# Will this change to a Trainium2 kernel pass its check?

The kernel runs 3 model parts in a row (tinystar, lstm, stablelm) on the 8 cores of one Trainium2 chip. It is written with Tile and Bass and kept as a source tree under src/, which a build step joins into one file. The check builds it, runs it in the instruction-level simulator with the race detector on, and compares the outputs with a reference. The source before the change passes.

## The change

~~~diff
--- a/src/lstm/plan.py
+++ b/src/lstm/plan.py
@@ -12,13 +12,13 @@
         Region("l.c0raw", 128 * 2, "begin", "begin"),
         Region("l.cell", c.SEQS * 4, "begin", "end"),
         Region("l.xown", 2 * c.X_BLOCKS * c.CHUNK * 2, "hand", "hand"),
-        Region("l.x0", x, "t1.up", "early"),
-        Region("l.x1", x, "t1.up", "values"),
-        Region("l.trail", c.KB * c.ROWS * 2, "t1.up", "end"),
+        Region("l.x0", x, "t1.up0", "early"),
+        Region("l.x1", x, "t1.up0", "values"),
+        Region("l.trail", c.KB * c.ROWS * 2, "t1.up0", "end"),
         Region("l.slice", 2 * c.SLOTS * c.CHUNK * 2, "hand", "end"),
         Region("l.mine", 128 * 2, "hand", "early"),
         Region("l.part", 5 * 128 * 2, "values", "end"),
-        Region("l.wos", c.KB * 128 * 2, "t1.down2", "end"),
+        Region("l.wos", c.KB * 128 * 2, "t1.down5", "end"),
         Region("l.bos", 128 * 2, "begin", "end"),
     ]
 
--- a/src/schedule.py
+++ b/src/schedule.py
@@ -15,7 +15,10 @@
 from src.stablelm.layer import StableLm
 from src.tinystar import plan as tinystar_plan
 from src.tinystar.layer import TinyStar
-STAGES = ["begin", "t0.att", "t0.up", "t0.down", "t1.att", "t1.up", "t1.down", "t1.down2", "hand", "early", "qkv", "scores", "values", "end"]
+STAGES = ["begin"]
+for _l in range(2):
+    STAGES += [f"t{_l}.att"] + [f"t{_l}.{_part}{_i}" for _part in ("up", "down") for _i in range(6)]
+STAGES += ["hand", "early", "qkv", "scores", "values", "end"]
 STATE = 7.5
 def regions():
     return consts.regions() + tinystar_plan.regions() + lstm_plan.regions() + stablelm_plan.regions()
@@ -51,10 +54,9 @@
     stream.issue(stable.keys.loads("t1.att"))
     tiny.attend(1)
     env.exchange.open(lstm.shared() + stable.shared() + homes, 16)
-    stream.issue(stable.keys.loads("t1.up"))
-    tiny.mlp(1, meanwhile=lambda: stable.keys.turn(15))
-    stream.issue(stable.keys.loads("t1.down"))
-    stream.issue(stable.keys.loads("t1.down2"))
+    tiny.mlp(1, meanwhile=lambda: stable.keys.turn(12))
+    stream.issue(stable.keys.loads("t1.down0"))
+    stream.issue(stable.w.qkv_loads())
     stream.issue(lstm.weight_slice())
 def steps(env, tiny, lstm, stable, y0, y1, outs):
     nc, rows = env.nc, tiny.result()
@@ -114,10 +116,9 @@
         stable.open()
         env.stream.hold(there)
         env.stream.issue(lstm.x_slice())
-        env.stream.issue(stable.w.qkv_loads())
         env.stream.trickle()
         env.stream.issue(stable.value_loads("hand"))
-        stable.keys.turn(8)
+        stable.keys.turn(10)
         weave.add(0, recurrence())
         weave.run()
         env.stream.pump(1e9)
--- a/src/stablelm/config.py
+++ b/src/stablelm/config.py
@@ -9,6 +9,7 @@
 RES = 4
 PIECES = 16
 PER = SEQS // PIECES
-KEYS_BY = (("t1.att", 6), ("t1.up", 8), ("t1.down", 12), ("t1.down2", 16))
+KEYS_BY = (("t1.att", 6), ("t1.up1", 9), ("t1.up3", 12), ("t1.up5", 15), ("t1.down0", 16))
 VALUES_BY = (("hand", 3), ("scores", 12), ("values", 16))
+WEIGHTS_FROM = ("t1.down1", "t1.down2", "t1.down3", "t1.down4")
 
--- a/src/stablelm/plan.py
+++ b/src/stablelm/plan.py
@@ -8,7 +8,7 @@
         Region("s.stack", 128 * 2, "begin", "begin"),
         Region("s.cols", 32 * 4, "begin", "qkv"),
         Region("s.turn", 2 * c.TURN * 4, "begin", "qkv"),
-        Region("s.x", c.HALF * 2, "t1.up", "end"),
+        Region("s.x", c.HALF * 2, "t1.up0", "end"),
         Region("s.hat", c.HALF * 2, "qkv", "qkv"),
         Region("s.h", c.KB * c.SEQS * 2, "qkv", "qkv"),
         Region("s.qk", 2 * c.SHARD * 4, "qkv", "qkv"),
@@ -26,11 +26,11 @@
         Region("s.half", c.HEADS * c.SEQS * 4, "values", "values"),
         Region("s.odd", c.HEADS * c.SEQS * 4, "values", "values"),
         Region("s.mix", 2 * c.SEQS * 2, "values", "values"),
-        Region("s.all", 16 * c.SEQS * 2, "t1.up", "end"),
-        Region("s.ys", 8 * c.SHARD * 2, "t1.up", "end"),
+        Region("s.all", 16 * c.SEQS * 2, "t1.up0", "end"),
+        Region("s.ys", 8 * c.SHARD * 2, "t1.up0", "end"),
         Region("s.res", c.SHARD * 2, "qkv", "end"),
     ]
-    out += [Region(f"s.wqkv{q}", c.KB // 4 * 3 * c.SHARD * 2, "t1.down", "qkv") for q in range(4)]
+    out += [Region(f"s.wqkv{q}", c.KB // 4 * 3 * c.SHARD * 2, c.WEIGHTS_FROM[q], "qkv") for q in range(4)]
     since = lambda table, i: next(stage for stage, n in table if i < n)
     out += [Region(f"s.k{i}", piece, since(c.KEYS_BY, max(i - 1, 0)), "scores") for i in range(c.PIECES + 1)]
     out += [Region(f"s.v{i}", piece, since(c.VALUES_BY, i), "values") for i in range(c.PIECES)]
--- a/src/tinystar/config.py
+++ b/src/tinystar/config.py
@@ -9,6 +9,7 @@
 HB = HIDDEN // P
 PIECES = 6
 DOWN_BLOCKS = HB // PIECES
+UP_COLS = DOWN_BLOCKS * P
 GROUP = 4
 GROUPS = HEADS // GROUP
 MASK_ROW, PEAK_ROW = 64, 96
--- a/src/tinystar/load.py
+++ b/src/tinystar/load.py
@@ -56,9 +56,9 @@
         yield self.o, [(self.o[:], blocks(w("w_o")), 3)]
     def up_loads(self):
         for i in range(c.PIECES):
-            t = self.env.arena.tile(f"t.wup{self.l}.{i}", [P, c.HIDDEN], BF16)
+            t = self.env.arena.tile(f"t.wup{self.l}.{i}", [P, c.KB, c.UP_COLS], BF16)
             self.up.append(t)
-            yield t, [(t[:], self.source("w_up")[i * P : (i + 1) * P, :], 2)]
+            yield t, [(t[:], blocks(self.source("w_up")[:, i * c.UP_COLS : (i + 1) * c.UP_COLS]), 2)]
     def down_loads(self):
         n = c.DOWN_BLOCKS * P
         for i in range(len(self.down), c.PIECES):
--- a/src/tinystar/mlp.py
+++ b/src/tinystar/mlp.py
@@ -3,12 +3,11 @@
 from src.tinystar import config as c
 BANKS = (2, 3, 4, 5)
 SUMS = ((0, slice(0, 512)), (1, slice(512, c.WIDTH)))
-EARLY = c.PIECES // 2
 class Mlp:
     def __init__(self, env):
         self.env = env
         self.ring = Ring(env, "up")
-        self.half, self.sums, self.added = (env.tc.alloc_semaphore(f"mlp_{n}") for n in ("half", "sums", "added"))
+        self.piece, self.sums, self.added = (env.tc.alloc_semaphore(f"mlp_{n}") for n in ("piece", "sums", "added"))
     def run(self, w, h, hid, x):
         env, nc = self.env, self.env.nc
         banks = [env.arena.bank(b, [P, P], F32, "up") for b in BANKS]
@@ -16,11 +15,13 @@
         with Section(env) as section:
             self.ring.open(section, banks, c.HB)
             self.up(w, h, hid)
-            section.finished(self.ring.full, c.HB, [h, *w.up])
+            for i in range(c.PIECES):
+                section.finished(self.ring.full, (i + 1) * c.DOWN_BLOCKS, [w.up[i]])
+                section.finished(self.piece, i + 1, [w.down[i]])
+            section.finished(self.ring.full, c.HB, [h])
             section.finished(self.ring.free, c.HB, [*banks, *env.biases.cols[1:]])
             self.down(w, hid, accs)
-            section.finished(self.half, 1, w.down[:EARLY])
-            section.finished(self.sums, 2, [hid, *w.down[EARLY:], env.biases.rows, env.consts.ones])
+            section.finished(self.sums, 2, [hid, env.biases.rows, env.consts.ones])
             for n, (acc, cols) in enumerate(accs):
                 nc.vector.wait_ge(self.sums, n + 1)
                 nc.vector.tensor_add(x[:, cols], x[:, cols], acc[:]).then_inc(self.added, 1)
@@ -28,9 +29,9 @@
     def up(self, w, h, hid):
         nc, bias = self.env.nc, self.env.biases.col("b_up", w.l)
         for n in range(c.HB):
-            acc = self.ring.fill(n)
+            acc, at = self.ring.fill(n), n % c.DOWN_BLOCKS * P
             for k in range(c.KB):
-                last = nc.tensor.matmul(acc[:], lhsT=w.up[k][:, n * P : (n + 1) * P], rhs=h[:, k, :], start=k == 0, stop=k == c.KB - 1)
+                last = nc.tensor.matmul(acc[:], lhsT=w.up[n // c.DOWN_BLOCKS][:, k, at : at + P], rhs=h[:, k, :], start=k == 0, stop=k == c.KB - 1)
             self.ring.filled(last)
             self.ring.take(nc.scalar, n)
             self.ring.taken(nc.scalar.activation(hid[:, n, :], acc[:], ACT.Gelu_apprx_tanh, bias=bias[:, n : n + 1]))
@@ -38,19 +39,13 @@
         nc, (row, ones) = self.env.nc, self.env.biases.row("b_down", w.l)
         for acc, cols in accs:
             nc.tensor.matmul(acc[:], lhsT=ones, rhs=row[:, cols], start=True, stop=False)
-        middle = EARLY * c.DOWN_BLOCKS
-        order = [(b, half) for b in range(middle) for half in range(2)]
-        order += [(b, half) for half in range(2) for b in range(middle, c.HB)]
-        seen = 0
-        for b, half in order:
-            acc, cols = accs[half]
-            if b >= seen:
-                self.ring.wait_taken(nc.tensor, b)
-                seen = b + 1
-            rhs = w.down[b // c.DOWN_BLOCKS][:, b % c.DOWN_BLOCKS, cols]
-            mm = nc.tensor.matmul(acc[:], lhsT=hid[:, b, :], rhs=rhs, start=False, stop=b == c.HB - 1)
-            if (b, half) == (middle - 1, 1):
-                mm.then_inc(self.half, 1)
-            if b == c.HB - 1:
-                mm.then_inc(self.sums, 1)
+        for b in range(c.HB):
+            piece, at = w.down[b // c.DOWN_BLOCKS], b % c.DOWN_BLOCKS
+            self.ring.wait_taken(nc.tensor, b)
+            for acc, cols in accs:
+                mm = nc.tensor.matmul(acc[:], lhsT=hid[:, b, :], rhs=piece[:, at, cols], start=False, stop=b == c.HB - 1)
+                if b == c.HB - 1:
+                    mm.then_inc(self.sums, 1)
+            if at == c.DOWN_BLOCKS - 1:
+                nc.tensor.sem_inc(self.piece, 1) if b == c.HB - 1 else mm.then_inc(self.piece, 1)
 
--- a/src/tinystar/plan.py
+++ b/src/tinystar/plan.py
@@ -2,15 +2,15 @@
 from src.tinystar import config as c
 def regions():
     out = [
-        Region("t.x", c.WIDTH * 4, "begin", "t1.down2"),
+        Region("t.x", c.WIDTH * 4, "begin", "hand"),
         Region("t.xin", c.WIDTH * 2, "begin", "t0.att"),
-        Region("t.hat", c.WIDTH * 2, "begin", "t1.up"),
-        Region("t.h", c.WIDTH * 2, "begin", "t1.up"),
+        Region("t.hat", c.WIDTH * 2, "begin", "t1.up5"),
+        Region("t.h", c.WIDTH * 2, "begin", "t1.up5"),
         Region("t.q", c.HEADS * 128 * 2, "begin", "t1.att"),
         Region("t.own", 2 * 128 * 2, "begin", "t1.att"),
         Region("t.v", 10 * 128 * 2, "begin", "t1.att"),
         Region("t.mix", c.WIDTH * 2, "begin", "t1.att"),
-        Region("t.hid", c.HIDDEN * 2, "t0.up", "t1.down2"),
+        Region("t.hid", c.HIDDEN * 2, "t0.up0", "t1.down5"),
         Region("t.which", 16 * 64 * 4, "begin", "begin"),
         Region("t.inv0", 2048, "begin", "t1.att"),
         Region("t.inv1", 2048, "begin", "t1.att"),
@@ -18,25 +18,23 @@
         Region("t.kv", 8 * 128 * 2, "begin", "t1.att"),
         Region("t.raw0", 8 * 256 * 2, "begin", "t0.att"),
         Region("t.raw1", 8 * 256 * 2, "begin", "t1.att"),
-        Region("t.rows", c.LAYERS * c.WIDTH * 2, "begin", "t1.down2"),
-        Region("t.cols0", 128 * 4, "begin", "t1.down2"),
-        Region("t.cols1", 128 * 4, "begin", "t1.down2"),
+        Region("t.rows", c.LAYERS * c.WIDTH * 2, "begin", "t1.down5"),
+        Region("t.cols0", 128 * 4, "begin", "t1.down5"),
+        Region("t.cols1", 128 * 4, "begin", "t1.down5"),
         Region("t.stack0", 128 * 2, "begin", "begin"),
         Region("t.stack1", 128 * 2, "begin", "begin"),
         Region("t.out", c.WIDTH * 2, "hand", "end"),
     ]
     out += [Region(f"t.p{i}", 1024, "begin", "t1.att") for i in range(6)]
     att = [("begin", "t0.att"), ("begin", "t1.att")]
-    up = [("begin", "t0.up"), ("t0.up", "t1.up")]
-    down = [("begin", "t0.down"), ("t0.down", "t1.down2")]
+    up, down = ("begin", "t0.up0"), ("begin", "t0.down0")
     for l in range(c.LAYERS):
         out += [
             Region(f"t.wq{l}", c.KB * c.WIDTH * 2, *att[l]),
             Region(f"t.wkv{l}", c.KB * 2 * c.HEAD * 2, *att[l]),
             Region(f"t.wo{l}", c.KB * c.WIDTH * 2, *att[l]),
         ]
-        out += [Region(f"t.wup{l}.{i}", c.HIDDEN * 2, *up[l]) for i in range(c.PIECES)]
-        last = lambda i: "t1.down" if l and i < c.PIECES // 2 else down[l][1]
-        out += [Region(f"t.wdown{l}.{i}", c.DOWN_BLOCKS * c.WIDTH * 2, down[l][0], last(i)) for i in range(c.PIECES)]
+        out += [Region(f"t.wup{l}.{i}", c.KB * c.UP_COLS * 2, up[l], f"t{l}.up{i}") for i in range(c.PIECES)]
+        out += [Region(f"t.wdown{l}.{i}", c.DOWN_BLOCKS * c.WIDTH * 2, down[l], f"t{l}.down{i}") for i in range(c.PIECES)]
     return out
 
~~~

## Review

The diff splits the section.finished calls in src/tinystar/mlp.py by weight piece and adds the semaphore mlp_piece. Where are Section, finished and Ring defined, and which other lines of src use finished?

~~~text
$ grep -rnE 'class |def finished|\.finished\(|def (fill|filled|take|taken|wait_taken|open)\b' src
src/tinystar/layer.py:20:class TinyStar:
src/tinystar/mlp.py:7:class Mlp:
src/tinystar/mlp.py:19:            section.finished(self.ring.full, c.HB, [h, *w.up])
src/tinystar/mlp.py:20:            section.finished(self.ring.free, c.HB, [*banks, *env.biases.cols[1:]])
src/tinystar/mlp.py:22:            section.finished(self.half, 1, w.down[:EARLY])
src/tinystar/mlp.py:23:            section.finished(self.sums, 2, [hid, *w.down[EARLY:], env.biases.rows, env.consts.ones])
src/tinystar/mlp.py:27:            section.finished(self.added, 2, [x, *(acc for acc, _ in accs)])
src/tinystar/project.py:31:class Product:
src/tinystar/attend.py:18:class Attention:
src/tinystar/load.py:13:class Biases:
src/tinystar/load.py:43:class Weights:
src/common/arena.py:8:class Region:
src/common/arena.py:40:class Arena:
src/common/stream.py:4:class Stream:
src/common/weave.py:5:class Wait:
src/common/weave.py:8:class Lane:
src/common/weave.py:12:class Weave:
src/common/consts.py:12:class Consts:
src/common/env.py:2:class Env:
src/common/exchange.py:6:class Exchange:
src/common/exchange.py:9:    def open(self, outs, sems):
src/common/pipeline.py:1:class Section:
src/common/pipeline.py:10:    def finished(self, sem, count, tiles):
src/common/pipeline.py:12:class Ring:
src/common/pipeline.py:16:    def open(self, section, banks, count):
src/common/pipeline.py:18:        section.finished(self.full, count, [])
src/common/pipeline.py:19:        section.finished(self.free, count, [])
src/common/pipeline.py:20:    def fill(self, n):
src/common/pipeline.py:24:    def filled(self, matmul):
src/common/pipeline.py:26:    def take(self, engine, n):
src/common/pipeline.py:28:    def taken(self, inst):
src/common/pipeline.py:30:    def wait_taken(self, engine, n):
src/lstm/step.py:4:class Gates:
src/lstm/output.py:9:class Slices:
src/lstm/layer.py:6:class Lstm:
src/lstm/layer.py:17:    def take(self, rows):
src/lstm/load.py:4:class Weights:
src/build.py:43:class Module:
src/build.py:112:            self.edit(n.lineno, line.index(n.name.encode(), line.index(b"class " if isinstance(n, ast.ClassDef) else b"def ", n.col_offset) + 4), n.name, self.prefix + n.name)
src/stablelm/layer.py:6:class StableLm:
(43 lines in all)
~~~

Section, finished and Ring are in src/common/pipeline.py at lines 1, 10 and 12, and the grep listed uses of finished in src/tinystar/mlp.py and in that file. What does finished do with several counts on one semaphore?

~~~text
$ cat -n src/common/pipeline.py | sed -n '1,40p'
1	class Section:
2	    def __init__(self, env):
3	        self.done = {}
4	        self.guard = env.tc.tile_critical(done=self.done)
5	    def __enter__(self):
6	        self.guard.__enter__()
7	        return self
8	    def __exit__(self, *error):
9	        return self.guard.__exit__(*error)
10	    def finished(self, sem, count, tiles):
11	        self.done.setdefault((sem, count), []).extend(tiles)
12	class Ring:
13	    def __init__(self, env, name):
14	        self.env = env
15	        self.full, self.free = (env.tc.alloc_semaphore(f"{name}_{n}") for n in ("full", "free"))
16	    def open(self, section, banks, count):
17	        self.banks = banks
18	        section.finished(self.full, count, [])
19	        section.finished(self.free, count, [])
20	    def fill(self, n):
21	        if n >= len(self.banks):
22	            self.env.nc.tensor.wait_ge(self.free, n - len(self.banks) + 1)
23	        return self.banks[n % len(self.banks)]
24	    def filled(self, matmul):
25	        matmul.then_inc(self.full, 1)
26	    def take(self, engine, n):
27	        engine.wait_ge(self.full, n + 1)
28	    def taken(self, inst):
29	        inst.then_inc(self.free, 1)
30	    def wait_taken(self, engine, n):
31	        engine.wait_ge(self.free, n + 1)
~~~

Lines 10 and 11 of src/common/pipeline.py key tiles by semaphore and count, so repeated keys extend one list, and line 4 hands that dictionary to tile_critical as done. In lib/concourse, where is it said how tile_critical treats done?

~~~text
$ grep -rnE 'tile_critical|done[:=]|\bdone\b' lib/concourse
(library or docs, not printed)
~~~

The grep showed the parameter done at lib/concourse/tile_rust.pyi line 854, under tile_critical at line 849. What does its description say about counts?

~~~text
$ cat -n lib/concourse/tile_rust.pyi | sed -n '845,910p'
(library or docs, not printed)
~~~

Lines 849 to 855 of the stub give only the signature of tile_critical; they do not show how done treats counts. The hunks of src/schedule.py move stream.issue of stable.w.qkv_loads from steps to tokens and drop issues of key loads. The earlier grep put Stream at src/common/stream.py line 4. In which order does it issue loads, onto which queues, and what holds one back?

~~~text
$ cat -n src/common/stream.py | sed -n '1,62p'
1	import math
2	from src.common.order import SYNC
3	RING, DEPTH = 3, 3
4	class Stream:
5	    def __init__(self, env):
6	        self.env, self.count, self.gate, self.queue = env, 0, None, []
7	        self.full()
8	        self.ring = [[env.tc.alloc_semaphore(f"stream{i}_{j}") for j in range(DEPTH)] for i in range(RING)]
9	    def full(self):
10	        self.width, self.depth, self.finer = RING, DEPTH, 1
11	    def trickle(self):
12	        self.width, self.depth, self.finer = 2, 1, 2
13	    def hold(self, inst):
14	        self.gate = inst
15	    def later(self, loads):
16	        self.queue.append(loads)
17	    def pump(self, megabytes, after=None):
18	        if after is not None:
19	            self.hold(after)
20	        while self.queue and megabytes > 0:
21	            load = next(self.queue[0], None)
22	            if load is None:
23	                self.queue.pop(0)
24	                continue
25	            megabytes -= sum(math.prod(part.shape) for part, _, _ in load[1]) * 2e-6
26	            self.issue([load])
27	    def need(self, tiles, count):
28	        while len(tiles) < count:
29	            assert self.queue, "a load is missing from the queue"
30	            self.pump(0.1)
31	    def issue(self, loads):
32	        for tile, parts, *others in loads:
33	            pieces = [piece for part, source, cuts in parts for piece in cut(part, source, cuts * self.finer)]
34	            sems = self.ring[self.count % self.width][: min(self.depth, len(pieces))]
35	            self.count += 1
36	            done = {(sem, 16 * len(pieces[i :: self.depth])): [tile, *others] for i, sem in enumerate(sems)}
37	            with self.env.tc.tile_critical(done=done):
38	                if self.gate is not None:
39	                    self.env.tc.add_manual_dep(self.env.tc.active_crit_inst, self.gate.ins.name, SYNC, reason="stream hold")
40	                    self.gate = None
41	                for n, (out, source) in enumerate(pieces):
42	                    sem, before = sems[n % self.depth], n // self.depth
43	                    if before:
44	                        self.env.nc.sync.wait_ge(sem, 16 * before)
45	                    self.env.nc.sync.dma_start(out=out, in_=source).then_inc(sem, 16)
46	def cut(part, source, cuts):
47	    cuts = math.gcd(cuts, part.shape[1])
48	    size = part.shape[1] // cuts
49	    return [(part[:, i * size : (i + 1) * size], source[:, i * size : (i + 1) * size]) for i in range(cuts)]
50	def blocks(source):
51	    return source.rearrange("(k p) n -> p k n", p=128)
~~~

Lines 41 to 45 of src/common/stream.py put each load's DMAs on nc.sync; lines 34 to 36 reuse up to three semaphore groups, and lines 38 to 40 apply a gate once. The diff's hunk at line 15 of src/schedule.py redefines the stages, and those at lines 51 and 114 change calls of issue and turn. Where do the arena stages, the keys' loads, the gate and turn stand now?

~~~text
$ cat -n src/schedule.py | sed -n '16,95p'
16	from src.tinystar import plan as tinystar_plan
17	from src.tinystar.layer import TinyStar
18	STAGES = ["begin", "t0.att", "t0.up", "t0.down", "t1.att", "t1.up", "t1.down", "t1.down2", "hand", "early", "qkv", "scores", "values", "end"]
19	STATE = 7.5
20	def regions():
21	    return consts.regions() + tinystar_plan.regions() + lstm_plan.regions() + stablelm_plan.regions()
22	def run(tc, ins, outs):
23	    with ExitStack() as stack:
24	        env = Env(tc, stack, Arena(tc, stack, regions(), STAGES))
25	        env.consts = consts.Consts(env.arena)
26	        env.stream = Stream(env)
27	        tiny, lstm, stable = TinyStar(env, ins), Lstm(env, ins), StableLm(env, ins)
28	        y0 = tc.nc.dram_tensor("y0_rows", [P, 8, 768], BF16)[:, :, :]
29	        y1 = tc.nc.dram_tensor("y1_parts", [P, 8, 5 * P], BF16)[:, :, :]
30	        env.exchange = Exchange(env)
31	        env.exchange.open(tiny.shared(), 2)
32	        tokens(env, tiny, lstm, stable, ins, [y0, y1])
33	        steps(env, tiny, lstm, stable, y0, y1, outs)
34	        env.exchange.close()
35	def tokens(env, tiny, lstm, stable, ins, homes):
36	    w, stream = tiny.w, env.stream
37	    tiny.begin(ins)
38	    stream.issue(w[0].query_loads())
39	    stream.hold(tiny.project(0))
40	    for loads in (w[0].out_loads, w[0].up_loads, w[0].down_loads, w[1].query_loads, w[1].out_loads):
41	        stream.issue(loads())
42	    tiny.attend(0)
43	    lstm.begin()
44	    stable.begin()
45	    stream.issue(w[1].up_loads())
46	    tiny.mlp(0)
47	    stream.issue(islice(w[1].down_loads(), 3))
48	    tiny.project(1)
49	    stream.issue(w[1].down_loads())
50	    stream.issue(lstm.w.gate_loads())
51	    stream.issue(stable.keys.loads("t1.att"))
52	    tiny.attend(1)
53	    env.exchange.open(lstm.shared() + stable.shared() + homes, 16)
54	    stream.issue(stable.keys.loads("t1.up"))
55	    tiny.mlp(1, meanwhile=lambda: stable.keys.turn(15))
56	    stream.issue(stable.keys.loads("t1.down"))
57	    stream.issue(stable.keys.loads("t1.down2"))
58	    stream.issue(lstm.weight_slice())
59	def steps(env, tiny, lstm, stable, y0, y1, outs):
60	    nc, rows = env.nc, tiny.result()
61	    weave = Weave(env, 7)
62	    part = env.arena.tile("l.part", [P, 5, P], BF16)
63	    def recurrence():
64	        lstm.open_pair(0)
65	        gates = lstm.recur(0)
66	        nc.scalar.preload_act_table_set("exp_and_others")
67	        yield 3.0
68	        yield Wait(6.5)
69	        lstm.drive(steps=1, first=0)
70	        lstm.finish(0, gates)
71	        stable.keys.turn(4)
72	        yield 2.5
73	        lstm.drive(steps=1, first=1)
74	        yield 2.5
75	        yield Wait(3.4)
76	        for i in range(1, lstm_config.STEPS):
77	            lstm.finish(i, lstm.recur(i))
78	            if i < 3:
79	                stable.keys.turn(3)
80	            yield 1.6
81	            wait = STATE
82	            if i == 1:
83	                weave.add(1, stablelm(), STATE)
84	            if i == 4:
85	                nc.scalar.dma_start(out=y0[:, 0, :], in_=rows[:])
86	                env.exchange.to_first(y0, rows[:])
87	            if i == 6:
88	                store_tokens(env, y0, outs[0])
89	            if i == 6:
90	                weave.add(2, others(), STATE + 1.5)
91	            if i % 2 and i + 1 < lstm_config.STEPS:
92	                lstm.open_pair((i + 1) // 2)
93	                lstm.drive()
94	                yield 3.2
95	                wait -= 3.2
~~~

Lines 54 to 58 of src/schedule.py issue the keys of three stages around tiny.mlp(1), with turn(15) as meanwhile, and then the lstm weight slice; the arena is built at line 24. The diff leaves one issue of key loads after the mlp. Where is KEYS_BY named, and who calls the meanwhile of mlp?

~~~text
$ grep -rnE 'KEYS_BY|WEIGHTS_FROM|meanwhile|def loads|def turn|self\.(turned|loaded|count|next|tiles|keys)\b|t1\.up|t1\.down|def qkv_loads|s\.wqkv|s\.k\{|l\.wos' src
src/tinystar/layer.py:76:    def mlp(self, l, meanwhile=None):
src/tinystar/layer.py:83:            if meanwhile:
src/tinystar/layer.py:84:                meanwhile()
src/tinystar/plan.py:5:        Region("t.x", c.WIDTH * 4, "begin", "t1.down2"),
src/tinystar/plan.py:7:        Region("t.hat", c.WIDTH * 2, "begin", "t1.up"),
src/tinystar/plan.py:8:        Region("t.h", c.WIDTH * 2, "begin", "t1.up"),
src/tinystar/plan.py:13:        Region("t.hid", c.HIDDEN * 2, "t0.up", "t1.down2"),
src/tinystar/plan.py:21:        Region("t.rows", c.LAYERS * c.WIDTH * 2, "begin", "t1.down2"),
src/tinystar/plan.py:22:        Region("t.cols0", 128 * 4, "begin", "t1.down2"),
src/tinystar/plan.py:23:        Region("t.cols1", 128 * 4, "begin", "t1.down2"),
src/tinystar/plan.py:30:    up = [("begin", "t0.up"), ("t0.up", "t1.up")]
src/tinystar/plan.py:31:    down = [("begin", "t0.down"), ("t0.down", "t1.down2")]
src/tinystar/plan.py:39:        last = lambda i: "t1.down" if l and i < c.PIECES // 2 else down[l][1]
src/tinystar/attend.py:7:def turn_values(env, raw, own, v):
src/tinystar/load.py:32:    def turn(self, i):
src/schedule.py:18:STAGES = ["begin", "t0.att", "t0.up", "t0.down", "t1.att", "t1.up", "t1.down", "t1.down2", "hand", "early", "qkv", "scores", "values", "end"]
src/schedule.py:54:    stream.issue(stable.keys.loads("t1.up"))
src/schedule.py:55:    tiny.mlp(1, meanwhile=lambda: stable.keys.turn(15))
src/schedule.py:56:    stream.issue(stable.keys.loads("t1.down"))
src/schedule.py:57:    stream.issue(stable.keys.loads("t1.down2"))
src/common/norm.py:21:def turn_rows(nc, turned, rows, ident, blocks):
src/common/norm.py:29:def turned_norm(env, h, hat, gain, bias, blocks, banks):
src/common/stream.py:6:        self.env, self.count, self.gate, self.queue = env, 0, None, []
src/common/stream.py:34:            sems = self.ring[self.count % self.width][: min(self.depth, len(pieces))]
src/common/stream.py:35:            self.count += 1
src/lstm/output.py:14:        self.w_o = self.env.arena.tile("l.wos", [P, c.KB, P], BF16)
src/lstm/plan.py:15:        Region("l.x0", x, "t1.up", "early"),
src/lstm/plan.py:16:        Region("l.x1", x, "t1.up", "values"),
src/lstm/plan.py:17:        Region("l.trail", c.KB * c.ROWS * 2, "t1.up", "end"),
src/lstm/plan.py:21:        Region("l.wos", c.KB * 128 * 2, "t1.down2", "end"),
src/stablelm/config.py:12:KEYS_BY = (("t1.att", 6), ("t1.up", 8), ("t1.down", 12), ("t1.down2", 16))
src/stablelm/layer.py:9:        self.keys, self.values = Keys(env, ins["stablelm_k_past"]), []
src/stablelm/layer.py:42:        sc = yield from attend.scores(env, self.qz, self.keys.turned)
src/stablelm/plan.py:11:        Region("s.x", c.HALF * 2, "t1.up", "end"),
src/stablelm/plan.py:29:        Region("s.all", 16 * c.SEQS * 2, "t1.up", "end"),
src/stablelm/plan.py:30:        Region("s.ys", 8 * c.SHARD * 2, "t1.up", "end"),
src/stablelm/plan.py:33:    out += [Region(f"s.wqkv{q}", c.KB // 4 * 3 * c.SHARD * 2, "t1.down", "qkv") for q in range(4)]
src/stablelm/plan.py:35:    out += [Region(f"s.k{i}", piece, since(c.KEYS_BY, max(i - 1, 0)), "scores") for i in range(c.PIECES + 1)]
src/stablelm/attend.py:17:def turn_scores(env, sc):
src/stablelm/attend.py:44:def turn_weights(env, p, pz):
(50 lines in all)
~~~

The grep placed the meanwhile at src/tinystar/layer.py lines 83 and 84, and did not show how Keys treats KEYS_BY. The diff's down() posts mlp_piece 6 with a bare nc.tensor.sem_inc, since the last matmul already increments mlp_sums. What do the docs say about sem_inc after a matmul, and about done?

~~~text
$ grep -rnE 'sem_inc|done=|tile_critical\(' docs
(library or docs, not printed)
~~~

The grep showed done described in docs/trainium-docs/programming-models/02-tile.md from line 135 to 160, but gave no line on sem_inc. When does a later access to a tile listed under one count wait, and what must each count, mlp_piece 6 included, guarantee?

~~~text
$ cat -n docs/trainium-docs/programming-models/02-tile.md | sed -n '132,172p'
(library or docs, not printed)
~~~

Lines 135 to 172 of 02-tile.md say that with done= Tile holds later code that depends on what the body does with a listed tile until the tile's value is reached, that the kernel has to list true values, and that ordering the body's own instructions is the kernel's work. So does sem_inc on nc.tensor post only after the last matmul has finished reading w.down[5], or does the sequencer run it ahead?

~~~text
$ grep -rnE 'def (sem_inc|sem_add|engine_nop|drain)\b|sem_inc\b.*(#|finish|complet|drain|order|sequencer|ahead|before|after|earlier|wait)|(sequencer|EventSemaphore).*(ahead|without waiting|does not wait|before the engine|in order|earlier)' lib/concourse
(library or docs, not printed)
~~~

The grep pointed to lib/concourse/hw_specs.py line 483, which names sem_inc among updates held until something has drained, and to lib/concourse/bass_primitives_rust.pyi line 195. In hw_specs.py, which queues hold such an instruction, and does the PE queue hold sem_inc for an unfinished matmul, which decides mlp_piece 6?

~~~text
$ cat -n lib/concourse/hw_specs.py | sed -n '474,530p'
(library or docs, not printed)
~~~

Lines 481 to 527 of hw_specs.py call sem_inc an update sent by the sequencer, held when it is the queue's next such update behind a WRITE whose store has not drained, and give the PE queue a window of 35 dispatched but unretired engine instructions; a full window stalls the sequencer, but no line there says that sem_inc waits for every earlier matmul to finish. What do the docs say of posts by sequencers beside engine completions, and of the race detector's verdict on waits other increments can meet?

~~~text
$ grep -rnE '[Rr]ace detector|semaphore race|[Ss]emaphore.{0,80}\brac(e|es|y)\b|different increments|sequencer.{0,120}(ahead|before the engine|earlier|in order)|sem_inc\(|then_inc.{0,100}(order|retire|complet)' docs
(library or docs, not printed)
~~~

The docs answered for posts: 02-psum.md line 214 says an engine-attached then_inc fires on completion while a trailing nop increment does not, and hw_specs.py lines 481 to 484 group sem_inc with such nops. No line gave the detector's rule for ambiguous waits. Which error does the check report for mlp_piece, if any?

## Verdict

1. The change lists w.down[i] under mlp_piece i + 1. Before, mlp_half and mlp_sums, both posted by then_inc of matmuls, guarded these tiles.
2. Pieces 0 to 4 post with mm.then_inc. The last matmul already posts mlp_sums, so piece 5 uses a bare nc.tensor.sem_inc.
3. 02-psum.md line 214 says that a trailing nop increment does not show completion; hw_specs.py lines 481 to 484 put sem_inc in that group, and lines 514 to 525 give the PE queue a window of 35 dispatched but unretired engine instructions. wait_taken orders it after the activations that free the ring, not after the final matmuls. Tile adds no waits between the body's instructions (02-tile.md line 118).
4. So the sixth increment can come before the matmul increments of earlier pieces. A wait for a lower count may be met by different increments; a wait for 6 does not cover the last matmuls on w.down[5]. stream.py lines 36 to 45 load later tiles; those over freed pieces likely get such waits. Semaphore race is the likely first report; a data race on w.down[5] is the alternative.
5. w.up[i] is closed: pipeline.py lines 24 and 25 post ring.full from each block's last matmul, and pieces are read in block order.
6. Open: arena placement and its peak, turn and keys.loads in the new order, and early qkv_loads on nc.sync were not read to the end. They weigh less.

Forecast: semaphore race.

## The check

~~~text
tile_stack_tinystar_lstm_stablelm.py: 32 modules, 1541 lines
E   concourse.bass_interp.WorkerRaceCondition: Worker process crashed during simulation: 1 (exit code 1), 2 (exit code 1), 3 (exit code 1), 4 (exit code 1), 5 (exit code 1), 6 (exit code 1), 7 (exit code 1), 8 (exit code 1)
E   Worker 1 raised bass_rust.SemaphoreRace: SP (I-9322) waits for semaphore $112 mlp_piece >= 4, which can be met by PE (I-1135) (incremented it to 1), PE (I-1147) (incremented it to 2), PE (I-1159) (incremented it to 3), PE (I-1171) (incremented it to 4) and also by PE (I-1135) (incremented it to 1), PE (I-1147) (incremented it to 2), PE (I-1159) (incremented it to 3), PE (I-1196) (incremented it to 6): on hardware the wait may pass after either.
E   (The other workers' errors are in this exception's `raised`, and on stderr.)
1 failed
~~~

## Finding the cause

The check reported SemaphoreRace on mlp_piece >= 4: PE increments I-1135, I-1147, I-1159, I-1171 can meet it, and so can the first three with I-1196, the sixth. Which lines of the changed src/tinystar/mlp.py post and list these counts, and does mlp_sums close on the last matmul?

~~~text
$ cat -n src/tinystar/mlp.py | sed -n '1,52p'
1	from src.common.pipeline import Ring, Section
2	from src.common.types import ACT, F32, P
3	from src.tinystar import config as c
4	BANKS = (2, 3, 4, 5)
5	SUMS = ((0, slice(0, 512)), (1, slice(512, c.WIDTH)))
6	class Mlp:
7	    def __init__(self, env):
8	        self.env = env
9	        self.ring = Ring(env, "up")
10	        self.piece, self.sums, self.added = (env.tc.alloc_semaphore(f"mlp_{n}") for n in ("piece", "sums", "added"))
11	    def run(self, w, h, hid, x):
12	        env, nc = self.env, self.env.nc
13	        banks = [env.arena.bank(b, [P, P], F32, "up") for b in BANKS]
14	        accs = [(env.arena.bank(b, [P, cols.stop - cols.start], F32, "sum"), cols) for b, cols in SUMS]
15	        with Section(env) as section:
16	            self.ring.open(section, banks, c.HB)
17	            self.up(w, h, hid)
18	            for i in range(c.PIECES):
19	                section.finished(self.ring.full, (i + 1) * c.DOWN_BLOCKS, [w.up[i]])
20	                section.finished(self.piece, i + 1, [w.down[i]])
21	            section.finished(self.ring.full, c.HB, [h])
22	            section.finished(self.ring.free, c.HB, [*banks, *env.biases.cols[1:]])
23	            self.down(w, hid, accs)
24	            section.finished(self.sums, 2, [hid, env.biases.rows, env.consts.ones])
25	            for n, (acc, cols) in enumerate(accs):
26	                nc.vector.wait_ge(self.sums, n + 1)
27	                nc.vector.tensor_add(x[:, cols], x[:, cols], acc[:]).then_inc(self.added, 1)
28	            section.finished(self.added, 2, [x, *(acc for acc, _ in accs)])
29	    def up(self, w, h, hid):
30	        nc, bias = self.env.nc, self.env.biases.col("b_up", w.l)
31	        for n in range(c.HB):
32	            acc, at = self.ring.fill(n), n % c.DOWN_BLOCKS * P
33	            for k in range(c.KB):
34	                last = nc.tensor.matmul(acc[:], lhsT=w.up[n // c.DOWN_BLOCKS][:, k, at : at + P], rhs=h[:, k, :], start=k == 0, stop=k == c.KB - 1)
35	            self.ring.filled(last)
36	            self.ring.take(nc.scalar, n)
37	            self.ring.taken(nc.scalar.activation(hid[:, n, :], acc[:], ACT.Gelu_apprx_tanh, bias=bias[:, n : n + 1]))
38	    def down(self, w, hid, accs):
39	        nc, (row, ones) = self.env.nc, self.env.biases.row("b_down", w.l)
40	        for acc, cols in accs:
41	            nc.tensor.matmul(acc[:], lhsT=ones, rhs=row[:, cols], start=True, stop=False)
42	        for b in range(c.HB):
43	            piece, at = w.down[b // c.DOWN_BLOCKS], b % c.DOWN_BLOCKS
44	            self.ring.wait_taken(nc.tensor, b)
45	            for acc, cols in accs:
46	                mm = nc.tensor.matmul(acc[:], lhsT=hid[:, b, :], rhs=piece[:, at, cols], start=False, stop=b == c.HB - 1)
47	                if b == c.HB - 1:
48	                    mm.then_inc(self.sums, 1)
49	            if at == c.DOWN_BLOCKS - 1:
50	                nc.tensor.sem_inc(self.piece, 1) if b == c.HB - 1 else mm.then_inc(self.piece, 1)
~~~

Lines 49 and 50 of src/tinystar/mlp.py post pieces 0 to 4 by then_inc of matmuls and the last by nc.tensor.sem_inc, and lines 47 and 48 post mlp_sums from both final matmuls. Does the kernel pass if mlp_piece ends at PIECES - 1 and mlp_sums 2 guards the last w.down piece?

The message names SP waiting for mlp_piece >= 4, a wait that the fourth PE increment (I-1171) can meet and so can I-1196, the increment to 6. Line 50 of src/tinystar/mlp.py, added by the change, posts the last piece with nc.tensor.sem_inc, because the last matmul already increments mlp_sums on line 48. The other five posts ride on matmuls and fire on their completion, while the sem_inc is sent by the PE sequencer, which may run ahead of unfinished matmuls. It can therefore raise the count before the fourth piece's matmuls end, and a wait on line 20's counts may pass early. Lines 47 and 48 already give a true completion for the last piece: mlp_sums reaches 2 with the final matmul.

~~~diff
--- a/src/tinystar/mlp.py
+++ b/src/tinystar/mlp.py
@@ -17,11 +17,12 @@
             self.up(w, h, hid)
             for i in range(c.PIECES):
                 section.finished(self.ring.full, (i + 1) * c.DOWN_BLOCKS, [w.up[i]])
-                section.finished(self.piece, i + 1, [w.down[i]])
+                if i + 1 < c.PIECES:
+                    section.finished(self.piece, i + 1, [w.down[i]])
             section.finished(self.ring.full, c.HB, [h])
             section.finished(self.ring.free, c.HB, [*banks, *env.biases.cols[1:]])
             self.down(w, hid, accs)
-            section.finished(self.sums, 2, [hid, env.biases.rows, env.consts.ones])
+            section.finished(self.sums, 2, [hid, w.down[c.PIECES - 1], env.biases.rows, env.consts.ones])
             for n, (acc, cols) in enumerate(accs):
                 nc.vector.wait_ge(self.sums, n + 1)
                 nc.vector.tensor_add(x[:, cols], x[:, cols], acc[:]).then_inc(self.added, 1)
@@ -46,6 +47,6 @@
                 mm = nc.tensor.matmul(acc[:], lhsT=hid[:, b, :], rhs=piece[:, at, cols], start=False, stop=b == c.HB - 1)
                 if b == c.HB - 1:
                     mm.then_inc(self.sums, 1)
-            if at == c.DOWN_BLOCKS - 1:
-                nc.tensor.sem_inc(self.piece, 1) if b == c.HB - 1 else mm.then_inc(self.piece, 1)
+            if at == c.DOWN_BLOCKS - 1 and b < c.HB - 1:
+                mm.then_inc(self.piece, 1)
 
~~~

The check likely passes: each of the five mlp_piece increments comes from a matmul in PE order, so a wait for count n is met by one set, and the last weight piece waits for mlp_sums 2 from the final matmul. The arena placement already built, so no memory error is expected.

~~~text
tile_stack_tinystar_lstm_stablelm.py: 32 modules, 1542 lines
Relative error of output 0 in the simulator: 4.519e-03
Relative error of output 1 in the simulator: 4.793e-03
Relative error of output 2 in the simulator: 5.906e-03
1 passed
~~~

The fix was run again with one part left out at a time (lines of the changed kernel):
- src/tinystar/mlp.py:20: needed; without it: E   AssertionError: tile_critical(done=...) (traced at src/common/pipeline.py:6): the body adds 5 to Sem112 (mlp_piece), but done= lists 6
- src/tinystar/mlp.py:24: not needed, the check passes without it.
- src/tinystar/mlp.py:49: needed; without it: E   AssertionError: tile_critical(done=...) (traced at src/common/pipeline.py:6): the body adds 6 to Sem112 (mlp_piece), but done= lists 5

What is left of the fix, which passes:

~~~diff
--- a/src/tinystar/mlp.py
+++ b/src/tinystar/mlp.py
@@ -17,7 +17,8 @@
             self.up(w, h, hid)
             for i in range(c.PIECES):
                 section.finished(self.ring.full, (i + 1) * c.DOWN_BLOCKS, [w.up[i]])
-                section.finished(self.piece, i + 1, [w.down[i]])
+                if i + 1 < c.PIECES:
+                    section.finished(self.piece, i + 1, [w.down[i]])
             section.finished(self.ring.full, c.HB, [h])
             section.finished(self.ring.free, c.HB, [*banks, *env.biases.cols[1:]])
             self.down(w, hid, accs)
@@ -46,6 +47,6 @@
                 mm = nc.tensor.matmul(acc[:], lhsT=hid[:, b, :], rhs=piece[:, at, cols], start=False, stop=b == c.HB - 1)
                 if b == c.HB - 1:
                     mm.then_inc(self.sums, 1)
-            if at == c.DOWN_BLOCKS - 1:
-                nc.tensor.sem_inc(self.piece, 1) if b == c.HB - 1 else mm.then_inc(self.piece, 1)
+            if at == c.DOWN_BLOCKS - 1 and b < c.HB - 1:
+                mm.then_inc(self.piece, 1)
 
~~~

## Why

In the changed src/tinystar/mlp.py, `down()` raised `mlp_piece` by `then_inc` on the last matmul of each of the first five `w.down` pieces, but by a bare `nc.tensor.sem_inc` for the sixth. The SemaphoreRace shows that SP's wait for `mlp_piece >= 4` could be met by I-1196, the sixth increment, in place of I-1171, the fourth. With the `sem_inc` and the listed count 6 both removed, the check passed; either removal alone stopped on a count mismatch, so the runs do not separate them. It passed with the sixth piece under `mlp_sums` 2 and also, in the reduced fix, under no count; what orders that piece there was not isolated.

In these runs, `mlp_piece` failed when a bare `sem_inc` joined the matmuls' increments, while weight-piece counts in mlp.py held where matmuls' `then_inc` alone raised them.

Read before the verdict: src/common/pipeline.py:1-40, lib/concourse/tile_rust.pyi:845-910, src/common/stream.py:1-62, src/schedule.py:16-95, docs/trainium-docs/programming-models/02-tile.md:132-172, lib/concourse/hw_specs.py:474-530.
